# Will this change to a Trainium2 kernel pass its check?

The kernel runs 4 model parts in a row (falcon, t5enc, olmo, t5dec) on the 8 cores of one Trainium2 chip. It is written with Tile and Bass and kept as a source tree under src/, which a build step joins into one file. The check builds it, runs it in the instruction-level simulator with the race detector on, and compares the outputs with a reference. The source before the change passes.

## The change

~~~diff
--- a/src/falcon/ln1.py
+++ b/src/falcon/ln1.py
@@ -3,7 +3,7 @@
 from src.common.exchange import BY_SENDER
 from src.common.norms import moments, root, shifted
 from src.common.pe import transposes
-from src.common.planner import Later, act_us, mm_us
+from src.common.planner import Later, act_us, load_us, mm_us
 from src.common.stream import Load
 from src.falcon.config import EPS
 from src.falcon.start import column
@@ -22,7 +22,6 @@
     def stats(i):
         return scope(lambda: nc.vector.bn_stats(st[:, i, :], x[:, i * 512 : (i + 1) * 512]))
     done = [k.op(f"stats{tag}.{i}", {"dve": (0.6, stats(i))}, [loaded[i], after], prio) for i in range(4)]
-    k.stats[tag] = done[-1]
     ag = k.op(f"aggr{tag}", {"dve": (0.27, scope(lambda: moments(nc, mv[:], st[:])))}, done, prio)
     rs, ready = plan_rstd(k, f"rs{tag}", mv, ag, prio)
     def norm():
@@ -32,7 +31,7 @@
         return nc.vector.tensor_scalar(xn[:], src, mv[:, 0:1], rs[:], ALU.subtract, ALU.mult)
     cost = 0.75 if chunks == KD else 0.07 + chunks * P / 2000.0
     return xn, k.op(f"norm{tag}", {"dve": (cost, scope(norm))}, [ready], prio)
-def plan_turn(k, tag, xn, normed, dst, gains, prio, ways, behind=None):
+def plan_turn(k, tag, xn, normed, dst, gains, prio, ways):
     nc, out, chunks = k.nc, {}, xn.shape[-1]
     per = min(8, chunks)
     scope = lambda emit: k.scoped(f"ln1_{tag}", emit)
@@ -52,8 +51,7 @@
                 nc.vector.tensor_scalar(
                     dst(d), tile[:, d - lo, :], column(k, gains[0], d), column(k, gains[1], d), ALU.mult, ALU.add
                 )
-        deps = [normed, k.ready_ident, behind]
-        t = k.op(f"turn{tag}.{lo}", {"pe": (mm_us(P, per), scope(pe))}, deps, prio, opens=bank)
+        t = k.op(f"turn{tag}.{lo}", {"pe": (mm_us(P, per), scope(pe))}, [normed, k.ready_ident], prio, opens=bank)
         k.turned = t
         half, prev = per // 2, None
         us, emit = {"act": (act_us(P, True), act), "dve": (0.27, dve)}[engine]
@@ -67,9 +65,9 @@
     return out
 class Ln1:
     def __init__(self, k):
-        self.k, self.x, self.loaded, self.share, self.xn = k, {}, {}, {}, {}
+        self.k, self.x, self.loaded, self.share = k, {}, {}, {}
         self.h0 = k.tile("h0", [P, 2, KD, P], key="h")
-        k.x_done, k.x_read, k.stats = {}, [], {}
+        k.x_done, k.x_read = {}, []
     def load_local(self, b, parts, prio):
         k = self.k
         x = self.x[b] = k.tile(f"x{b}", [P, D], key="x", plus=b * 4 * KB)
@@ -87,21 +85,20 @@
         k, nc = self.k, self.k.nc
         early = self.share_load("q", 0, 2, 4, nc.scalar)
         emit = lambda: k.stream.aside([early], nc.scalar)
-        self.loaded["q"] = [k.op("xq", {"act": (0.5, emit)}, [k.ready_pid_act], -0.5, lag=4.5)] * 4
-        self.load_local(1, 1, 0.2)
+        self.loaded["q"] = [k.op("xq", {"act": (0.5, emit)}, [k.ready_pid_act], -0.5, lag=8.5)] * 4
+        k.op("xq.share", {"sp": (load_us(0.5), lambda: None)}, prio=0.3)
         late = self.share_load("h", 4 * KB, 4, 2, nc.sync)
         self.loaded["h"] = [k.load("xh", 0.5, [late], prio=0.5)] * 4
-    def normalize(self, b, after=None):
-        self.xn[b], self.k.x_done[b] = plan_ln1_block(self.k, b, self.x[b], self.loaded[b], b, after=after)
-    def turn(self, b, ways, behind=None):
-        dst, normed = (lambda d: self.h0[:, b, d, :]), self.k.x_done[b]
-        return plan_turn(self.k, b, self.xn[b], normed, dst, ("g_a", "b_a"), b + 0.5, ways, behind)
-    def normalize_share(self, tag, n, into, prio, after, lag, behind=None):
+    def normalize(self, b, ways, after=None):
+        xn, normed = plan_ln1_block(self.k, b, self.x[b], self.loaded[b], b, after=after)
+        self.k.x_done[b] = normed
+        return plan_turn(self.k, b, xn, normed, lambda d: self.h0[:, b, d, :], ("g_a", "b_a"), b + 0.5, ways)
+    def normalize_share(self, tag, n, into, prio, after, lag):
         k = self.k
         xn, normed = plan_ln1_block(k, tag, self.x[tag], self.loaded[tag], prio, chunks=n, after=after)
         own = k.tile("own_" + tag, [P, n, P], key="x_late", plus={"q": 8, "h": 10}[tag] * KB)
         gains = ("g_a" + tag, "b_a" + tag)
-        at = plan_turn(k, tag, xn, normed, lambda d: own[:, d, :], gains, prio, (("s0", "act"),), behind)
+        at = plan_turn(k, tag, xn, normed, lambda d: own[:, d, :], gains, prio, (("s0", "act"),))
         send = lambda: k.ex.exchange("ln1" + tag, into[:], own[:].rearrange("p d t -> p (d t)"), BY_SENDER, group=tag)
         self.share[tag] = k.send(f"send_{tag}", send, list(set(at.values())), prio, lag)
         k.x_read.append(k.settle(f"settle_{tag}", tag, self.share[tag], 22.0, 8.5))
--- a/src/falcon/qkv.py
+++ b/src/falcon/qkv.py
@@ -25,12 +25,15 @@
     size = cols.stop - cols.start
     acc, steps = Later(lambda: k.tagged("acc", (P, 2, 256), name="kq")), []
     step = 4 if size > P else 8
-    for f in range(2):
-        for lo in range(0, KD, step):
+    for lo in range(0, KD, step):
+        for f in range(2):
             def pe(f=f, lo=lo):
                 t = acc.opened()
                 weight, ks = lambda d, f: k.w_qkv[name, d // 8][:, d % 8, block(f)], range(lo, lo + step)
-                project_T(nc, lambda f: t[:, f, :size], weight, rhs, [f], ks, start=lo == 0, stop=lo + step == KD)
+                project_T(
+                    nc, lambda f: t[:, f, :size], weight, rhs, [f], ks, start=(lo, f) == (0, 0),
+                    stop=(lo + step, f) == (KD, 1), skip_group_check=True,
+                )
             needs = [k.ready_w[name, lo // 8], *(deps[d] for d in range(lo, lo + step))]
             steps.append((f"{f}.{lo}", mm_us(size, step), pe, needs))
     first, prev = k.chain(f"{name[2]}{n}", f"qkv{n}", "acc", steps, prio, after)
@@ -67,7 +70,6 @@
         needs = [k.ready_w["w_v", lo // 8], *(deps[d] for d in range(lo, lo + 4))]
         steps.append((lo, mm_us(FC, 4), pe, needs))
     first, prev = k.chain(f"v{b}", f"qkv{b // 2}", bank, steps, prio, after)
-    k.last_pe = prev
     dst, src = k.v[:, b, :, 0:DH], lambda: acc[:].rearrange("p (h e) -> p h e", h=HC)
     return k.op(
         f"v{b}.out",
@@ -81,26 +83,23 @@
     k.k_done, k.q_done, k.v_done = {}, {}, {}
     ln = Ln1(k)
     ln.load_local(0, 2, 0.1)
+    ln.load_local(1, 1, 0.14)
     plan_loads_qkv(k)
     ln.load_shares()
-    place = lambda b: (slice(b * P, (b + 1) * P), lambda d: ln.h0[:, b, d, :])
-    ln.normalize(0)
-    at = ln.turn(0, (("s0", "dve"), ("s1", "act")))
-    k.keep_warm_op("warm_k", 8, [k.turned], 19.9)
+    def project(b, at):
+        cols, src = slice(b * P, (b + 1) * P), lambda d: ln.h0[:, b, d, :]
+        k.k_done[b] = plan_kq(k, b, "w_k", src, cols, at, 20 + b)
+        k.q_done[b] = plan_kq(k, b, "w_q", src, cols, at, 22 + b)
+        k.v_done[b] = plan_v(k, b, src, at, 24 + b, bank=f"s{1 - b}")
+    at = ln.normalize(0, (("s0", "dve"), ("s1", "act")))
+    k.keep_warm_op("warm_k", 24, [k.turned], 19.9)
     k.zero_rest(k.x_done[0])
-    plan_vectors(k, ("b_k", "b_q", "b_v"), 0.5, 0.9, k.ready_ident, at[KD - 1])
-    cols, src = place(0)
-    k.k_done[0] = plan_kq(k, 0, "w_k", src, cols, at, 20)
-    k.q_done[0] = plan_kq(k, 0, "w_q", src, cols, at, 20, k.keep_warm_op("warm_q", 52, [k.last_pe], 20))
-    turned = ln.normalize_share("q", 4, k.h_mid, 0.6, at[0], 11.0, behind=k.last_pe)
-    ln.normalize(1, after=k.stats["q"])
+    plan_vectors(k, ("b_k", "b_q", "b_v"), 0.5, 0.9, k.ready_ident, at[KD - 1], bank="pv")
+    project(0, at)
+    at = ln.normalize(1, (("pv", "dve"), ("pv", "act")))
+    turned = ln.normalize_share("q", 4, k.h_mid, 0.6, at[0], 11.0)
     plan_alibi(k, after=turned)
-    k.v_done[0] = plan_v(k, 0, src, at, 20.5, turned, bank="s0")
-    at = ln.turn(1, (("pv", "dve"), ("pv", "act")), behind=k.last_pe)
-    cols, src = place(1)
-    for name, done in (("w_k", k.k_done), ("w_q", k.q_done)):
-        done[1] = plan_kq(k, 1, name, src, cols, at, 21)
-    k.v_done[1] = plan_v(k, 1, src, at, 21.5, bank="s1")
+    project(1, at)
     ln.normalize_share("h", 8, k.h_in, 2.5, at[0], 15.0)
     for n in (1, 2, 3):
         sent = ln.share["q" if n == 1 else "h"]
--- a/src/falcon/start.py
+++ b/src/falcon/start.py
@@ -1,10 +1,10 @@
 import numpy as np
 from concourse import bass
-from src.common.config import ACTF, ALU, BF16, F32, KD, MASKED, P
+from src.common.config import ACTF, ALU, BF16, D, F32, KD, MASKED, P
 from src.common.constants import fill_below
-from src.common.pe import keep_warm
+from src.common.pe import accumulate, keep_warm
 from src.common.planner import Later, mm_us
-from src.common.stream import Load, on_all
+from src.common.stream import Load, on_all, one_row
 from src.falcon.config import HC, T
 def plan_constants(k):
     nc, op, const = k.nc, k.op, k.const
@@ -17,15 +17,23 @@
     k.ready_zeros = op("zeros", {"dve": (0.2, lambda: const.make("zeros"))}, prio=-2)
     k.ready_ident = op("ident", {"pool": (0.7, lambda: const.make("ident", "minus_half"))}, prio=0)
     k.ready_pid_act = op("pid_act", {"act": (2.3, lambda: k.prog.pid(nc.scalar))}, prio=-1)
-    op("warm_up", {"pe": (7.0, lambda: warm_up(74))}, [k.ready_zeros], prio=-1)
+    op("warm_up", {"pe": (4.8, lambda: warm_up(50))}, [k.ready_zeros], prio=-1)
     pid = op("pid_dve", {"dve": (2.0, lambda: k.prog.pid(nc.vector))}, prio=-1)
     k.vec, k.ready_vec = {}, {}
-    raw = k.tile("ga_ba_raw", [P, 2, KD])
+    raw = k.tile("ga_ba_row", [1, 2, D], key="w_o")
     ab = k.tile("ga_ba", [P, 2, KD], F32)
-    column = lambda name: k.ins[name][:].rearrange("(p n) -> p n", p=P)
-    loads = [Load(raw, column(name), raw[:, i, :]) for i, name in enumerate(("g_a", "b_a"))]
-    loaded = k.load("ga_ba", 0.1, loads, prio=0.12)
-    c = op("ga_ba", {"dve": (0.1, lambda: nc.vector.tensor_copy(ab[:], raw[:]))}, [loaded], 0.1)
+    columns = Later(lambda: k.tagged("pv", (P, 2 * KD), name="ga_ba_t"))
+    def turn():
+        for n in range(2 * KD):
+            row = raw[:, n // KD, n % KD :: KD]
+            out = columns.opened()[:, n : n + 1]
+            accumulate(nc, out, [(row, const.ident[0:1, 0:1])], start=n == 0, stop=n == 2 * KD - 1)
+    def copy():
+        nc.vector.tensor_copy(ab[:].rearrange("p a n -> p (a n)"), columns[:])
+    loads = [Load(raw, one_row(k.ins[name][:]), raw[:, i, :]) for i, name in enumerate(("g_a", "b_a"))]
+    loaded = k.load("ga_ba", 0.02, loads, prio=0.12)
+    t = op("turn_ga_ba", {"pe": (2.2, turn)}, [loaded, k.ready_ident], -0.5, opens="pv")
+    c = op("ga_ba", {"dve": (0.1, copy)}, [t], 0.1, closes=[t])
     _put_vectors(k, ab, ("g_a", "b_a"), KD, c)
     for tag, n in (("q", 4), ("h", 8)):
         own = k.tile("ga_ba_" + tag, [P, 2, n], F32)
@@ -41,7 +49,7 @@
     for i, name in enumerate(names):
         k.vec[name] = (tile[:].rearrange("p a b -> p (a b)"), i * width)
         k.ready_vec[name] = ready
-def plan_vectors(k, names, load_prio, prio, load_after, turn_after):
+def plan_vectors(k, names, load_prio, prio, load_after, turn_after, bank="s1"):
     nc = k.nc
     count = [k.ins[n].shape[0] // P for n in names]
     raw = k.tile("rows_" + names[0], [sum(count), P])
@@ -53,10 +61,10 @@
         loads.append(k.op(name, {"pool": (1.0, emit)}, [load_after], load_prio, lag=3.0))
         k.vec[name] = (out, at)
         at += n
-    turned = Later(lambda: k.tagged("s1", (P, sum(count)), BF16, name="cols_t"))
+    turned = Later(lambda: k.tagged(bank, (P, sum(count)), BF16, name="cols_t"))
     def turn():
         nc.tensor.transpose(turned.open()[:], raw[:], k.const.ident[: sum(count), : sum(count)])
-    t = k.op("turn_" + names[0], {"pe": (0.2, turn)}, [*loads, k.ready_ident, turn_after], prio, opens="s1")
+    t = k.op("turn_" + names[0], {"pe": (0.2, turn)}, [*loads, k.ready_ident, turn_after], prio, opens=bank)
     copy = lambda: nc.vector.tensor_copy(out[:], turned[:])
     c = k.op("cols_" + names[0], {"dve": (0.2, copy)}, [t], prio, closes=[t])
     for name in names:
~~~

## Review

The diff gives ga_ba_row the key "w_o", drops k.stats, the reads of k.last_pe and its assignment in plan_v, and adds skip_group_check and a bank argument. Which lines of src/ name the key w_o, these two attributes, and the flag skip_group_check?

~~~text
$ grep -rnE 'w_o\b|last_pe|k\.stats|skip_group_check|load_us|one_row|plan_vectors|keep_warm_op' src
src/common/stream.py:12:def one_row(vector):
src/common/pe.py:24:        nc.tensor.matmul(out, in_, ident, start=start and n == 0, stop=stop, skip_group_check=True)
src/common/planner.py:10:def load_us(mbytes):
src/common/planner.py:121:        return self.op(name, {"sp": (load_us(mbytes), emit)}, deps, prio, lag=lag, pace=pace)
src/t5dec/config.py:17:        "w_q": cols, "w_k": cols, "w_v": cols, "w_o": cols, "w_cq": cols, "w_ck": cols, "w_cv": cols, "w_co": cols,
src/t5dec/plan.py:3:from src.common.stream import by_rows, one_row
src/t5dec/plan.py:31:    return [st.filled(f"{name}_row", [1, width], one_row(st.ins[name]))]
src/olmo/config.py:16:        "w_q": cols, "w_k": cols, "w_v": cols, "g_qn": (ALL8,), "g_kn": (ALL8,), "w_o": cols, "g_a2": (ALL8,),
src/olmo/plan.py:3:from src.common.stream import Load, one_row
src/olmo/plan.py:38:    loads = [Load(s.grow, one_row(ins[m]), s.grow[:, j, :]) for j, m in enumerate(("g_qn", "g_kn", "g_a2"))]
src/olmo/plan.py:44:    one = s.filled("wo", [P, KD, CW], s.ins["w_o"].rearrange("(h e) n -> e h n", e=E))
src/olmo/attention.py:27:        open_masked(s.nc, ps[:, i * P :], s.const.causal[:, 0, :], s.const.ident[:], skip_group_check=True)
src/olmo/attention.py:31:        accumulate(s.nc, s.sc[i][h][:], [pair], start=False, skip_group_check=True)
src/olmo/ffn.py:11:    return accumulate(s.nc, s.gu[m][:, j, cols], [pair], start=start, stop=k == KD - 1, skip_group_check=True)
src/olmo/spreads.py:25:        accumulate(nc, ps[:, i, :, :], pairs, start=i == 0, skip_group_check=True)
src/falcon/config.py:16:        "w_o": (None, DIE), "b_o": (DIE,),
src/falcon/start.py:14:    k.keep_warm_op = lambda name, count, after, prio: op(
src/falcon/start.py:44:def plan_vectors(k, names, load_prio, prio, load_after, turn_after):
src/falcon/plan.py:7:    w_o=32, mix_in=48,
src/falcon/qkv.py:7:from src.falcon.start import column, plan_alibi, plan_vectors
src/falcon/qkv.py:37:    k.last_pe = prev
src/falcon/qkv.py:70:    k.last_pe = prev
src/falcon/qkv.py:89:    k.keep_warm_op("warm_k", 8, [k.turned], 19.9)
src/falcon/qkv.py:91:    plan_vectors(k, ("b_k", "b_q", "b_v"), 0.5, 0.9, k.ready_ident, at[KD - 1])
src/falcon/qkv.py:94:    k.q_done[0] = plan_kq(k, 0, "w_q", src, cols, at, 20, k.keep_warm_op("warm_q", 52, [k.last_pe], 20))
src/falcon/qkv.py:95:    turned = ln.normalize_share("q", 4, k.h_mid, 0.6, at[0], 11.0, behind=k.last_pe)
src/falcon/qkv.py:96:    ln.normalize(1, after=k.stats["q"])
src/falcon/qkv.py:99:    at = ln.turn(1, (("pv", "dve"), ("pv", "act")), behind=k.last_pe)
src/falcon/qkv.py:121:    plan_vectors(k, ("b_up", "g_m", "b_m"), 8.2, 8.2, k.k_done[2], k.q_done[4])
src/falcon/ln1.py:25:    k.stats[tag] = done[-1]
src/falcon/ln1.py:72:        k.x_done, k.x_read, k.stats = {}, [], {}
src/falcon/oproj.py:17:        return by_blocks(k.ins["w_o"][bass.ds((gi * 4 + xor_index(c, i & 3)) * FC, FC), :])
src/falcon/oproj.py:18:    loads = k.filled_parts("w_o", 8, [P, 2, DC], lambda i: lambda: w_o_rows(i), "w_o")
src/falcon/oproj.py:19:    k.w_o = [one.tile for one in loads]
src/falcon/oproj.py:20:    k.ready_w_o = [k.load(f"w_o{i}", 0.25, [one], prio=1.2, pace=k.k_done[4]) for i, one in enumerate(loads)]
src/falcon/oproj.py:41:            pairs = ((k.mix_in[s][:, i, f, :], k.w_o[i][:, f, :]) for f in range(2))
src/falcon/oproj.py:43:        steps.append((i, mm_us(DC, 2), pe, [arrived, k.ready_w_o[i]]))
src/t5enc/config.py:19:        "w_q": cols, "w_k": cols, "w_v": cols, "pos_bias": (ALL8, None), "w_o": cols, "g_m": (ALL8,),
src/t5enc/plan.py:12:    w_o=76, qt=84, kt=87,
src/t5enc/plan.py:64:    rows = ins["w_o"][:, :].rearrange("(r p j) n -> p r j n", p=P, j=2)
(45 lines in all)
~~~

The grep shows falcon/plan.py line 7 placing w_o at 32, and falcon/oproj.py lines 17-20 as its other holder; load_us is at planner.py line 10. The diff puts ga_ba_row at that key. Which keys lie near 32 in falcon/plan.py, and which PSUM tags are defined?

~~~text
$ cat -n src/falcon/plan.py | sed -n '1,60p'
1	from src.common.arena import X_AT, Plan
2	from src.common.config import KB
3	SBUF = dict(
4	    w_up0=0, w_up1=16,
5	    x_late=0,
6	    h_in=16,
7	    w_o=32, mix_in=48,
8	    h2=64,
9	    x2=80,
10	    mix_src=88,
11	    x=92, xn=100, h=108, w_qkv=124, v=148, ka=153, qa=161, pt=169, mix=181, junk=182,
12	    w_up2=92, w_up3=108,
13	    w_down1=124, w_down2=140, recv=156, part=168, rest=181,
14	)
15	BANKS = dict(acc=(0, 1), s0=(2,), s1=(3,), st=(4,), pv=(6, 7))
16	def plan():
17	    fixed = {name: at * KB for name, at in SBUF.items()}
18	    return Plan({**fixed, "rows": X_AT["t5enc"]}, [(189 * KB, 204 * KB)])
~~~

The w_o grep pointed to planner.py line 10, which defines load_us, and line 121, which returns an op with that cost. How do k.op, opens, closes and scheduling order instructions?

~~~text
$ cat -n src/common/planner.py | sed -n '1,80p'
1	from src.common.config import F32
2	from src.common.order import behind
3	from src.common.program import Layer
4	def mm_us(n, count=1):
5	    return count * max(n / 1950.0 + 0.0005, 0.026)
6	def act_us(n, scaled=False):
7	    return (0.27 if scaled else 0.18) + n / 1200.0
8	def dve_us(n, rate=1):
9	    return 0.07 + n / (960.0 * rate)
10	def load_us(mbytes):
11	    return mbytes / 0.29
12	SEM_US = 0.12
13	class Op:
14	    __slots__ = ("name", "ways", "deps", "prio", "opens", "closes", "lag", "end", "seq", "engine", "last", "pace")
15	    def __init__(self, name, ways, deps, prio, opens, closes, lag, seq, pace):
16	        self.name, self.ways, self.prio, self.lag = name, ways, prio, lag
17	        self.opens = (opens,) if isinstance(opens, str) else opens or ()
18	        self.closes = [c if isinstance(c, tuple) else (c, c.opens[0]) for c in closes]
19	        self.deps = [d for d in (*deps, pace) if d is not None]
20	        self.seq, self.end, self.engine, self.last, self.pace = seq, None, None, None, pace
21	class Planner:
22	    def __init__(self, banks, pace):
23	        self.ops, self.clock, self.draw = [], {}, pace
24	        self.slots = {tag: [0.0] * n for tag, n in banks.items()}
25	        self.turn = {tag: 0 for tag in banks}
26	    def op(self, name, ways, deps=(), prio=0, opens=None, closes=(), lag=SEM_US, pace=None):
27	        one = Op(name, ways, deps, prio, opens, list(closes), lag, len(self.ops), pace)
28	        self.ops.append(one)
29	        return one
30	    def _start(self, o, eng):
31	        ready = 0.0
32	        for d in o.deps:
33	            ready = max(ready, d.end + (d.lag if d.engine != eng else 0.0))
34	        for tag in o.opens:
35	            slot = self.slots[tag][self.turn[tag]]
36	            if slot is None:
37	                return None
38	            ready = max(ready, slot)
39	        return max(ready, self.clock.get(eng, 0.0))
40	    def _pick(self, avail):
41	        first, able = {}, {}
42	        for o in avail:
43	            found = [(s + cost, s, eng) for eng, (cost, _) in o.ways.items() if (s := self._start(o, eng)) is not None]
44	            if found:
45	                _, start, eng = min(found)
46	                able.setdefault(eng, []).append((start, o))
47	                first[eng] = min(first.get(eng, start), start)
48	        assert able, "planner: every available op waits for a PSUM bank, such as " + avail[0].name
49	        eng = min(first, key=first.get)
50	        start, o = min(
51	            ((start, o) for start, o in able[eng] if start <= first[eng] + 0.02), key=lambda so: (so[1].prio, so[1].seq)
52	        )
53	        return o, eng, start
54	    def run(self):
55	        waits, users, avail, held = {}, {}, [], {}
56	        for o in self.ops:
57	            pending = [d for d in o.deps if d.end is None]
58	            for d in pending:
59	                users.setdefault(d, []).append(o)
60	            if pending:
61	                waits[o] = len(pending)
62	            else:
63	                avail.append(o)
64	        self.ops = []
65	        while avail:
66	            o, eng, start = self._pick(avail)
67	            avail.remove(o)
68	            for tag in o.opens:
69	                turn = self.turn[tag]
70	                held[o, tag], self.slots[tag][turn] = turn, None
71	                self.turn[tag] = (turn + 1) % len(self.slots[tag])
72	            cost, emit = o.ways[eng]
73	            o.engine, o.end = eng, start + cost
74	            self.clock[eng] = o.end
75	            o.last = emit()
76	            if o.pace:
77	                self.draw(o.last, o.pace.last)
78	            for opener, tag in o.closes:
79	                assert (opener, tag) in held, f"planner: {o.name} closes {opener.name}, which holds no bank"
80	                self.slots[tag][held.pop((opener, tag))] = o.end + SEM_US
~~~

plan.py line 7 places w_o at 32 and mix_in at 48; line 15 gives acc two banks, s0 and s1 one each, pv two. The diff feeds accumulate and project_T one start flag over several output regions. How does common/pe.py (named in the grep) pass start, stop and skip_group_check on?

~~~text
$ cat -n src/common/pe.py | sed -n '1,60p'
1	from src.common.config import KD, P
2	def accumulate(nc, out, pairs, start=True, stop=True, then=None, **how):
3	    pairs = list(pairs)
4	    for n, (lhsT, rhs) in enumerate(pairs):
5	        last = nc.tensor.matmul(
6	            out, lhsT=lhsT, rhs=rhs, start=start and n == 0, stop=stop and n == len(pairs) - 1, **how
7	        )
8	        if then:
9	            then(last)
10	    return last
11	def project_T(nc, out, weight, x, ms=range(2), ks=range(KD), **how):
12	    for m in ms:
13	        last = accumulate(nc, out(m), ((weight(k, m), x(k)) for k in ks), **how)
14	    return last
15	def keep_warm(nc, n, ps, zeros, width=512, **how):
16	    how = {"start": True, "stop": True, **how}
17	    for _ in range(n):
18	        nc.tensor.matmul(ps, zeros[:, 0:P], zeros[:, 0:width], **how)
19	def transposes(nc, pairs, ident):
20	    for out, in_ in pairs:
21	        nc.tensor.transpose(out, in_, ident)
22	def turns(nc, pairs, ident, start=True, stop=True):
23	    for n, (out, in_) in enumerate(pairs):
24	        nc.tensor.matmul(out, in_, ident, start=start and n == 0, stop=stop, skip_group_check=True)
25	def slots(x):
26	    return x.rearrange("t (d k) -> t k d", k=KD)
27	def turn_slots(nc, views, x, ident):
28	    for n, view in enumerate(views):
29	        transposes(nc, ((view[:, i, :], slots(x)[:, 8 * n + i, :]) for i in range(8)), ident)
30	def split_copy(nc, out, ps, first):
31	    if first:
32	        nc.vector.tensor_copy(out=out[:, 0:first, :], in_=ps[:, 0:first, :])
33	    if first < out.shape[1]:
34	        nc.scalar.copy(out[:, first:, :], ps[:, first:, :])
35	def column_to_all(nc, ps, terms, ident, **how):
36	    return accumulate(nc, ps, ((term.broadcast_to([term.shape[0], P]), ident) for term in terms), **how)
37	def row_to_all(nc, ps, row, ones):
38	    return accumulate(nc, ps, [(ones[0:1, :], row)])
39	def row_to_columns(nc, ps, rows, ones):
40	    n = rows.shape[1]
41	    for k in range(n):
42	        accumulate(nc, ps[:, k : k + 1], [(rows[:, k, :], ones[0:1, 0:1])], start=k == 0, stop=k == n - 1)
~~~

planner.py lines 30-53 show that an op waits while the slot whose turn it is, in a tag that it opens, is unclosed, and line 48 asserts that some available op can start. How do lines 81 on deal with leftover ops, chain, settle and send?

~~~text
$ cat -n src/common/planner.py | sed -n '81,160p'
81	            for u in users.get(o, ()):
82	                waits[u] -= 1
83	                if not waits[u]:
84	                    del waits[u]
85	                    avail.append(u)
86	        assert not waits, "planner: unreachable ops, such as " + next(iter(waits)).name
87	class Later:
88	    def __init__(self, make):
89	        self.make, self.tile = make, None
90	    def open(self):
91	        self.tile = self.make()
92	        return self.tile
93	    def opened(self):
94	        return self.open() if self.tile is None else self.tile
95	    def __getitem__(self, key):
96	        return self.tile[key]
97	class Planned(Layer):
98	    def __init__(self, prog, name, plan, tags):
99	        super().__init__(prog, name, plan)
100	        pace = lambda later, earlier: behind(self.tc, later, earlier, "pacing")
101	        self.planner = Planner({tag: len(order) for tag, order in tags.items()}, pace)
102	        self.planner.clock["sp"] = 0.9
103	        self.op = self.planner.op
104	        self.turns = {tag: self.banks(order) for tag, order in tags.items()}
105	    def tagged(self, tag, shape, dtype=F32, name=None):
106	        return self.turns[tag].next(list(shape), dtype, name or tag)
107	    def scoped(self, scope, emit):
108	        def run():
109	            with self.nc.named_scope(scope):
110	                return emit()
111	        return run
112	    def chain(self, name, scope, tag, steps, prio, after=None):
113	        first = prev = None
114	        for step, us, emit, deps in steps:
115	            ways, opens = {"pe": (us, self.scoped(scope, emit))}, None if first else tag
116	            prev = self.op(f"{name}.{step}", ways, [prev or after, *deps], prio, opens=opens)
117	            first = first or prev
118	        return first, prev
119	    def load(self, name, mbytes, loads, deps=(), prio=0, pace=None, lag=2.3, parts=False):
120	        emit = lambda: (self.stream.load_parts if parts else self.stream.load)(loads)
121	        return self.op(name, {"sp": (load_us(mbytes), emit)}, deps, prio, lag=lag, pace=pace)
122	    def send(self, name, emit, deps, prio, lag):
123	        return self.op(name, {"pool": (0.5, self.scoped(name, emit))}, deps, prio, lag=lag)
124	    def exchange(self, name, plan, group, zones, deps, prio, lag):
125	        def emit():
126	            self.ex.send(plan, group)
127	            self.ex.arrive(name, zones)
128	        return self.send(name, emit, deps, prio, lag)
129	    def settle(self, name, group, sent, us, prio):
130	        a = self.op(name + ".wait", {name: (us, lambda: None)}, [sent], lag=0.0)
131	        return self.op(name, {"pool": (0.1, self.scoped(name, lambda: self.ex.settle(group)))}, [a], prio)
~~~

The grep shows falcon/qkv.py lines 37, 70, 94, 95, 96, 99 and 121 around the change. What do plan_kq, plan_v and their bank uses look like in full?

~~~text
$ cat -n src/falcon/qkv.py | sed -n '8,87p'
8	def plan_loads_qkv(k):
9	    nc, k.w_qkv, k.ready_w = k.nc, {}, {}
10	    for n, (name, prio, parts) in enumerate((("w_k", 0.15, 2), ("w_q", 0.35, 1), ("w_v", 0.4, 1))):
11	        size, loads = KD // parts, []
12	        for part in range(parts):
13	            src = by_rows(k.ins[name][:, :])[:, part * size : (part + 1) * size, :]
14	            one = k.filled(f"{name}_sb{part}", [P, size, FC], src, key="w_qkv", plus=(8 * n + 4 * part) * KB)
15	            loads.append((one.tile, k.load(f"{name}{part}", 1.0 / parts, [one], prio=prio)))
16	        for half in range(2):
17	            w, op = loads[half * parts // 2]
18	            k.w_qkv[name, half] = w if parts == 2 else w[:, 8 * half : 8 * half + 8, :]
19	            k.ready_w[name, half] = op
20	    k.v = k.tile("v", [P, NB, HC, DH + 1])
21	    k.op("v_ones", {"dve": (0.1, lambda: nc.vector.memset(k.v[:, :, :, DH], 1.0))}, prio=0)
22	def plan_kq(k, n, name, rhs, cols, deps, prio, after=None):
23	    nc = k.nc
24	    bias, dst = {"w_k": ("b_k", k.ka), "w_q": ("b_q", k.qa)}[name]
25	    size = cols.stop - cols.start
26	    acc, steps = Later(lambda: k.tagged("acc", (P, 2, 256), name="kq")), []
27	    step = 4 if size > P else 8
28	    for f in range(2):
29	        for lo in range(0, KD, step):
30	            def pe(f=f, lo=lo):
31	                t = acc.opened()
32	                weight, ks = lambda d, f: k.w_qkv[name, d // 8][:, d % 8, block(f)], range(lo, lo + step)
33	                project_T(nc, lambda f: t[:, f, :size], weight, rhs, [f], ks, start=lo == 0, stop=lo + step == KD)
34	            needs = [k.ready_w[name, lo // 8], *(deps[d] for d in range(lo, lo + step))]
35	            steps.append((f"{f}.{lo}", mm_us(size, step), pe, needs))
36	    first, prev = k.chain(f"{name[2]}{n}", f"qkv{n}", "acc", steps, prio, after)
37	    k.last_pe = prev
38	    halves = [(e, slice(64 * e, 64 * e + 64)) for e in range(2)]
39	    def act(f):
40	        for e, r in halves:
41	            last = nc.scalar.activation(dst[r, f, e, cols], acc[r, f, :size], ACTF.Identity, bias=column(k, bias, f)[r])
42	        return last
43	    def dve(f):
44	        for e, r in halves:
45	            last = nc.vector.tensor_scalar(dst[r, f, e, cols], acc[r, f, :size], column(k, bias, f)[r], None, ALU.add)
46	        return last
47	    def out(name, fs, deps, closes=()):
48	        run = lambda one: lambda: [one(f) for f in fs][-1]
49	        ways = {
50	            "act": (2 * len(fs) * act_us(size, True), k.scoped(f"qkv{n}", run(act))),
51	            "dve": (2 * len(fs) * (0.15 + dve_us(size)), k.scoped(f"qkv{n}", run(dve))),
52	        }
53	        if n < 2:
54	            del ways["dve"]
55	        return k.op(name, ways, [*deps, k.ready_vec[bias], *k.zeroed], 9, closes=closes)
56	    if n < 2:
57	        half = out(f"{name[2]}{n}.out0", (0,), [prev])
58	        return out(f"{name[2]}{n}.out1", (1,), [prev, half], [first])
59	    return out(f"{name[2]}{n}.out", (0, 1), [prev], [first])
60	def plan_v(k, b, lhs, deps, prio, after=None, bank="acc"):
61	    nc = k.nc
62	    acc, steps = Later(lambda: k.tagged(bank, (P, FC), name="v_acc")), []
63	    for lo in range(0, KD, 4):
64	        def pe(lo=lo):
65	            pairs = ((lhs(d), k.w_qkv["w_v", d // 8][:, d % 8, :]) for d in range(lo, lo + 4))
66	            accumulate(nc, acc.opened()[:], pairs, start=lo == 0, stop=lo + 4 == KD)
67	        needs = [k.ready_w["w_v", lo // 8], *(deps[d] for d in range(lo, lo + 4))]
68	        steps.append((lo, mm_us(FC, 4), pe, needs))
69	    first, prev = k.chain(f"v{b}", f"qkv{b // 2}", bank, steps, prio, after)
70	    k.last_pe = prev
71	    dst, src = k.v[:, b, :, 0:DH], lambda: acc[:].rearrange("p (h e) -> p h e", h=HC)
72	    return k.op(
73	        f"v{b}.out",
74	        {
75	            "act": (act_us(FC), k.scoped(f"qkv{b // 2}", lambda: nc.scalar.copy(dst, src()))),
76	            "dve": (0.06 + dve_us(FC), k.scoped(f"qkv{b // 2}", lambda: nc.vector.tensor_copy(dst, src()))),
77	        },
78	        [prev], 9, closes=[first],
79	    )
80	def plan_ln1_qkv(k):
81	    k.k_done, k.q_done, k.v_done = {}, {}, {}
82	    ln = Ln1(k)
83	    ln.load_local(0, 2, 0.1)
84	    plan_loads_qkv(k)
85	    ln.load_shares()
86	    place = lambda b: (slice(b * P, (b + 1) * P), lambda d: ln.h0[:, b, d, :])
87	    ln.normalize(0)
~~~

qkv.py lines 26-36 show the old order, f outside lo, one start per f, in a [P, 2, 256] F32 tile; the change sets one start per tile, as row_to_columns does. Hazards: start flag scope, the tile at key w_o, pv, s0 and s1 bank order, xn reuse, lost load order. How are keyed tiles created and released?

~~~text
$ grep -rnE 'def (tile|filled|filled_parts|_place|release|free|next|banks|load|load_parts|aside|behind|at|take)\b|tile_pool|release|overlap|\bplus\b|add_dep|one_row|def __(init|enter|exit)__.*plan' src/common
src/common/arena.py:35:    def next(self, shape, dtype=F32, name="turn"):
src/common/arena.py:42:    def tile(self, plan, name, shape, dtype=BF16, key=None, plus=0, bufs=1):
src/common/arena.py:44:        at = plan.place(key or name, size * bufs) + plus
src/common/stream.py:12:def one_row(vector):
src/common/stream.py:24:    def load(self, loads, *, depth=RING, desc=None, gate=(), after=None):
src/common/stream.py:31:    def load_parts(self, loads):
src/common/stream.py:36:    def aside(self, loads, queue):
src/common/order.py:4:def behind(tc, later, earlier, reason):
src/common/program.py:32:    def __init__(self, prog, name, plan):
src/common/program.py:38:    def tile(self, name, shape, dtype=BF16, **how):
src/common/program.py:43:    def filled(self, name, shape, src, out=None, **how):
src/common/program.py:46:    def filled_parts(self, name, count, shape, src, key=None):
src/common/program.py:47:        place = lambda n: {} if key is None else dict(key=key, plus=n * size_of(shape, BF16))
src/common/program.py:55:    def banks(self, order):
src/common/planner.py:98:    def __init__(self, prog, name, plan, tags):
src/common/planner.py:119:    def load(self, name, mbytes, loads, deps=(), prio=0, pace=None, lag=2.3, parts=False):
~~~

The grep shows tile at arena.py line 42 placing by key plus offset, and next at line 35 for bank turns. The lines did not yet show a release. Does arena.py track who held the bytes at 32 KB before w_o, and how does next rotate banks?

~~~text
$ cat -n src/common/arena.py | sed -n '1,70p'
1	from concourse import mybir
2	from src.common.config import BF16, F32, KB, P
3	SBUF_BYTES = 212_480
4	BANK, BANKS = 2048, 8
5	CONST_AT = 209_792
6	X_AT = {"t5enc": 32 * KB, "olmo": 140 * KB, "olmo own": 31 * KB, "t5dec": 128 * KB}
7	def size_of(shape, dtype):
8	    size = mybir.dt.size(dtype)
9	    for n in shape[1:]:
10	        size *= n
11	    return -(-size // 32) * 32
12	class Plan:
13	    def __init__(self, fixed, small, banks=()):
14	        self.fixed, self.free, self.placed = fixed, [list(stretch) for stretch in small], {}
15	        self.banks = dict(banks)
16	        self.asked = set()
17	    def check(self):
18	        entries = {*self.fixed, *(("bank", name) for name in self.banks)}
19	        assert self.asked >= entries, entries - self.asked
20	    def leave(self, n):
21	        self.free[n][0] = self.free[n][1]
22	    def place(self, key, size):
23	        self.asked.add(key)
24	        if key in self.fixed:
25	            return self.fixed[key]
26	        if key not in self.placed:
27	            stretch = next((s for s in self.free if s[0] + size <= s[1]), None)
28	            assert stretch, f"no {size} bytes left for {key}: {self.free}"
29	            self.placed[key] = stretch[0]
30	            stretch[0] += size
31	        return self.placed[key]
32	class Banks:
33	    def __init__(self, arena, order):
34	        self.arena, self.order, self.turn = arena, list(order), 0
35	    def next(self, shape, dtype=F32, name="turn"):
36	        index = self.order[self.turn % len(self.order)]
37	        self.turn += 1
38	        return self.arena.bank(f"{name}_b{index}", index, shape, dtype)
39	class Arena:
40	    def __init__(self, sbuf, psum):
41	        self.sbuf, self.psum = sbuf, psum
42	    def tile(self, plan, name, shape, dtype=BF16, key=None, plus=0, bufs=1):
43	        size = size_of(shape, dtype)
44	        at = plan.place(key or name, size * bufs) + plus
45	        assert shape[0] <= P and at + size * bufs <= SBUF_BYTES, (name, at, size)
46	        return self.sbuf.tile(list(shape), dtype, name=name, offset=at, bufs=bufs)
47	    def bank(self, name, index, shape, dtype=F32):
48	        assert index * BANK + size_of(shape, dtype) <= BANKS * BANK, (name, index)
49	        return self.psum.tile(list(shape), dtype, name=name, offset=BANK * index)
~~~

arena.py lines 42-49 show offsets without release there, and lines 35-38 show next rotating banks per opening; plan.py line 18 also puts key rows at 32 KB, since arena.py line 6 gives 32 KB for t5enc. In what order are falcon's tiles, plan stages and the run made?

~~~text
$ grep -rnE '\.run\(|plan_[a-z0-9_]+\(|k\.tile\(|filled(_parts)?\(|"rows"|"pv"|bank=|"st"|"s[01]"' src/falcon
src/falcon/stages.py:18:    k.h_mid = k.tile("h_mid", [P, 8, KD // 4 * P], key="h", plus=8 * KB)
src/falcon/stages.py:19:    k.h_in = k.tile("h_in", [P, 8, KD // 2 * P])
src/falcon/stages.py:20:    k.mix_in = [k.tile(f"mix_in{s}", [P, 8, 2, P], key="mix_in", plus=s * 4 * KB) for s in range(NS)]
src/falcon/stages.py:21:    k.h2 = [k.tile(f"h2_{s}", [P, 4, 4, P], key="h2", plus=s * 4 * KB) for s in range(NS)]
src/falcon/stages.py:22:    k.st2 = [k.tile(f"st2_{s}", [P, 4, 6], F32) for s in range(NS)]
src/falcon/stages.py:24:    plan_constants(k)
src/falcon/stages.py:25:    plan_zero_scores(k)
src/falcon/stages.py:26:    plan_ln1_qkv(k)
src/falcon/stages.py:27:    plan_loads_o(k)
src/falcon/stages.py:28:    k.junk = [(k.tile(f"junk{n}", [P, 512], key="junk", plus=n * KB), None) for n in range(2)]
src/falcon/stages.py:29:    mix_src = [k.tile(f"mix_src{s}", [P, 2, 2, P], key="mix_src", plus=s * KB) for s in range(NS)]
src/falcon/stages.py:30:    mixed = [plan_attention(k, j, mix_src[j // 2]) for j in range(NB)]
src/falcon/stages.py:31:    sent = [plan_exchange_mix(k, s, mix_src[s], mixed[2 * s : 2 * s + 2]) for s in range(NS)]
src/falcon/stages.py:32:    stats = [plan_o_proj(k, s, sent[s]) for s in range(NS)]
src/falcon/stages.py:33:    k.h2_in = [plan_ln2(k, s, stats[s]) for s in range(NS)]
src/falcon/stages.py:35:    plan_load_w_up(k, 0, k.x_read, 1.3, pace=k.k_done[4])
src/falcon/stages.py:36:    plan_load_w_up(k, 2, [*k.x2_ready, k.x_done[1]], 1.4, pace=k.k_done[4])
src/falcon/stages.py:37:    plan_load_w_up(k, 3, qkv(0) + qkv(2), 1.5, pace=k.k_done[4])
src/falcon/stages.py:38:    plan_load_w_up(k, 1, qkv(4) + qkv(6), 1.6)
src/falcon/stages.py:43:        plan_up(k, s, [k.h2_in[s], k.o_done[2]], after)
src/falcon/stages.py:44:    plan_load_w_down(k, 1, qkv(6), 1.7, pace=k.hid_ready[1][1])
src/falcon/stages.py:45:    plan_load_w_down(k, 2, mixed, 1.8)
src/falcon/stages.py:46:    plan_load_w_down(k, 3, k.up_read[3][0:1], 1.9)
src/falcon/stages.py:47:    plan_load_w_down(k, 0, k.up_read[3][1:2], 2.0)
src/falcon/stages.py:48:    k.planner.run()
src/falcon/stages.py:51:    k.rows = [k.tile(f"rows{s}", [P, 8, DC], key="rows", plus=s * 8 * KB) for s in range(NS)]
src/falcon/stages.py:52:    k.final = [k.tile(f"final{s}", [P, DC], key="mix_src", plus=s * KB) for s in range(NS - 1)]
src/falcon/stages.py:54:    k.recv = [k.tile(f"recv{s}", [P, 3, DC], key="recv", plus=s * 3 * KB) for s in range(NS)]
src/falcon/stages.py:58:        for lo, width, ready in plan_down(k, s):
src/falcon/stages.py:60:                plan_rows_to_all(k, s, ready)
src/falcon/stages.py:62:                plan_rows_to_rank0(k, s, lo, width, ready)
src/falcon/stages.py:63:    k.planner.run()
src/falcon/down.py:13:def plan_down(k, s):
src/falcon/down.py:14:    rest = k.tile(f"rest{s}", [P, DC], F32, key="rest", plus=s * 2 * KB)
src/falcon/down.py:19:        bank, cut, columns = ("acc", "s0", "acc", "s1")[n % 4], slice(lo, lo + width), range(lo, lo + width, P)
src/falcon/down.py:21:            bank = "pv" if lo < 2 * P else "acc"
src/falcon/down.py:24:            got.update(dict.fromkeys(columns, _plan_other(k, s, i, cut, bank, rest, so_far)))
src/falcon/down.py:26:            done.append((lo, width, _plan_own(k, s, cut, bank, rest, so_far)))
src/falcon/down.py:31:def _plan_own(k, s, cut, bank, rest, so_far):
src/falcon/down.py:42:def _plan_other(k, s, i, cut, bank, rest, so_far):
(147 lines in all)
~~~

stages.py lines 24-27 and 48 show plan_constants, then plan_loads_o, which creates w_o at oproj.py line 18, and the run only afterwards, so w_o is created before any ga_ba_row access is emitted. What do the docs say of overlapping placed tiles and the reach of a start flag?

~~~text
$ grep -rnE 'offset=|[Oo]verlap|released|still (live|in use)|pending.zero|start=True|zero region|skip_group' docs
(library or docs, not printed)
~~~

02-tile.md line 48 says placed tiles may overlap and that a first write gets waits; 06-advanced-details.md line 154 says that on TRN2 a start resets the written bits of the destination's 2 KiB bank, in the 32-partition quadrants that it writes. From the ln1.py hunks: where do xn and x of 0, 1, q and h lie?

~~~text
$ cat -n src/falcon/ln1.py | sed -n '10,87p'
10	def plan_rstd(k, name, mv, after, prio):
11	    nc, out, ve = k.nc, k.tile(name, [P, 1], F32), k.tile(name + "_ve", [P, 1], F32)
12	    a = k.op(name + "_ve", {"dve": (0.1, lambda: shifted(nc.vector, ve[:], mv[:, 1:2], 1.0, EPS))}, [after], prio)
13	    power = lambda: root(nc, out[:], ve[:], k.const.minus_half[:, 0:1])
14	    return out, k.op(name, {"pool": (0.6, power)}, [a, k.ready_ident], prio)
15	def plan_ln1_block(k, tag, x, loaded, prio, chunks=KD, after=None):
16	    nc = k.nc
17	    st = k.tile("ln1_st", [P, 4, 6], F32, bufs=2)
18	    mv = k.tile("ln1_mv", [P, 2], F32, bufs=2)
19	    key, plus = {0: ("xn", 0), 1: ("xn", 4 * KB), "q": ("x_late", 12 * KB), "h": ("x_late", 14 * KB)}[tag]
20	    xn = k.tile(f"xn_{tag}", [P, P, chunks], key=key, plus=plus)
21	    scope = lambda emit: k.scoped(f"ln1_{tag}", emit)
22	    def stats(i):
23	        return scope(lambda: nc.vector.bn_stats(st[:, i, :], x[:, i * 512 : (i + 1) * 512]))
24	    done = [k.op(f"stats{tag}.{i}", {"dve": (0.6, stats(i))}, [loaded[i], after], prio) for i in range(4)]
25	    k.stats[tag] = done[-1]
26	    ag = k.op(f"aggr{tag}", {"dve": (0.27, scope(lambda: moments(nc, mv[:], st[:])))}, done, prio)
27	    rs, ready = plan_rstd(k, f"rs{tag}", mv, ag, prio)
28	    def norm():
29	        src = x[:].rearrange("p (a b) -> p a b", b=KD)
30	        if chunks < KD:
31	            src = src[:, :, bass.ds((k.prog.pid(nc.vector) % (KD // chunks)) * chunks, chunks)]
32	        return nc.vector.tensor_scalar(xn[:], src, mv[:, 0:1], rs[:], ALU.subtract, ALU.mult)
33	    cost = 0.75 if chunks == KD else 0.07 + chunks * P / 2000.0
34	    return xn, k.op(f"norm{tag}", {"dve": (cost, scope(norm))}, [ready], prio)
35	def plan_turn(k, tag, xn, normed, dst, gains, prio, ways, behind=None):
36	    nc, out, chunks = k.nc, {}, xn.shape[-1]
37	    per = min(8, chunks)
38	    scope = lambda emit: k.scoped(f"ln1_{tag}", emit)
39	    for n, (bank, engine) in enumerate(ways):
40	        lo = n * per
41	        tile = Later(lambda bank=bank: k.tagged(bank, (P, per, P), BF16, name="ln1_t"))
42	        def pe(lo=lo, tile=tile):
43	            t = tile.open()
44	            transposes(nc, ((t[:, i, :], xn[:, :, lo + i]) for i in range(per)), k.const.ident[:])
45	        def act(first, lo=lo, tile=tile):
46	            for d in range(first, first + half):
47	                nc.scalar.activation(
48	                    dst(d), tile[:, d - lo, :], ACTF.Identity, bias=column(k, gains[1], d), scale=column(k, gains[0], d)
49	                )
50	        def dve(first, lo=lo, tile=tile):
51	            for d in range(first, first + half):
52	                nc.vector.tensor_scalar(
53	                    dst(d), tile[:, d - lo, :], column(k, gains[0], d), column(k, gains[1], d), ALU.mult, ALU.add
54	                )
55	        deps = [normed, k.ready_ident, behind]
56	        t = k.op(f"turn{tag}.{lo}", {"pe": (mm_us(P, per), scope(pe))}, deps, prio, opens=bank)
57	        k.turned = t
58	        half, prev = per // 2, None
59	        us, emit = {"act": (act_us(P, True), act), "dve": (0.27, dve)}[engine]
60	        for first in (lo, lo + half):
61	            prev = k.op(
62	                f"evac{tag}.{first}", {engine: (half * us, scope(lambda emit=emit, first=first: emit(first)))},
63	                [t, k.ready_vec[gains[0]], prev], prio, closes=[t] if first > lo else (),
64	            )
65	            for d in range(first, first + half):
66	                out[d] = prev
67	    return out
68	class Ln1:
69	    def __init__(self, k):
70	        self.k, self.x, self.loaded, self.share, self.xn = k, {}, {}, {}, {}
71	        self.h0 = k.tile("h0", [P, 2, KD, P], key="h")
72	        k.x_done, k.x_read, k.stats = {}, [], {}
73	    def load_local(self, b, parts, prio):
74	        k = self.k
75	        x = self.x[b] = k.tile(f"x{b}", [P, D], key="x", plus=b * 4 * KB)
76	        ops = []
77	        for i in range(parts):
78	            c = slice(i * D // parts, (i + 1) * D // parts)
79	            one = Load(x, k.ins["x"][b * P : (b + 1) * P, c], x[:, c])
80	            ops.append(k.load(f"x{b}.{i}", 0.5 / parts, [one], prio=prio, parts=parts > 1))
81	        self.loaded[b] = [ops[i * parts // 4] for i in range(4)]
82	    def share_load(self, tag, plus, first, per, engine):
83	        k = self.k
84	        x = self.x[tag] = k.tile(f"x{tag}", [P, D], key="x_late", plus=plus)
85	        return Load(x, lambda: k.ins["x"][bass.ds((k.prog.pid(engine) // per + first) * P, P), :])
86	    def load_shares(self):
87	        k, nc = self.k, self.k.nc
~~~

ln1.py lines 17-18 give ln1_st and ln1_mv two buffers each, so q now likely follows 0 and h likely follows 1. The docs grep pointed to 02-tile.md line 48. Is a placed tile's wait set by creation or by emitted writes, as the w_o and ln1_st hazards need?

~~~text
$ cat -n docs/trainium-docs/programming-models/02-tile.md | sed -n '30,68p'
(library or docs, not printed)
~~~

02-tile.md line 48 answers that the wait follows tiles written earlier on the same bytes, so emitted writes decide rather than creation; line 62 warns of a deadlock at the compile when a single instruction reads from one tile and writes to another that shares its bytes. Does the check accept the changed kernel with its w_o, ln1_st, start-flag and bank orders?

## Verdict

1. The change places ga_ba_row at w_o (plan.py:7), turns it on PE through a pv bank, interleaves f under lo in plan_kq with one start flag, and normalizes block 1 before share q.
2. w_o: oproj.py:18 creates it before the run (stages.py:27, 48), but oproj.py:20 paces its loads on k_done[4]; 02-tile.md:48 makes a tile's first write wait for the last use of the tiles written before it on the same bytes. Row loads and turn are likely emitted long before.
3. Start flag: the tile of qkv.py:26 spans one 2048-byte bank; by 06-advanced-details.md:154 a start on TRN2 resets the written bits of that bank in the 32-partition quadrants that it writes, so f=1 may begin with start false. The new turn() in start.py fills ga_ba_t in the one-start pattern of pe.py:39-42.
4. Banks: pv holds two; turn_ga_ba has prio -0.5 and is likely emitted before turn1, whose evacuations need ga_ba (ln1.py:63). The two new pv openings, turn_ga_ba and the turn of plan_vectors for b_k, have closers in the diff; the two of turn1, on pv before the change too, close at ln1.py:63.
5. ln1_st and ln1_mv: two buffers (ln1.py:17-18). Share h follows norm1 through at[0]. Share q likely reuses buffer 0 after evac1, with norm0 before that only by the planner's likely order.
6. The buffer order in step 5 weighs most; x0 loads first and norm0 has prio 0, so it likely holds. Still open, weighed as small: qkv.py, stream.py's ring and start.py were not read beyond the lines printed above.

Forecast: passes.

## The check

~~~text
tile_stack_falcon_t5_olmo_t5dec.py: 50 modules, 3270 lines
Relative error of output 0 in the simulator: 4.741e-03
Relative error of output 1 in the simulator: 6.352e-03
Relative error of output 2 in the simulator: 7.200e-03
Relative error of output 3 in the simulator: 8.164e-03
1 passed
~~~

## What the pass rests on

The kernel passed with all four errors at or below 8.164e-03, so the change is accepted; the run did not show why. The start flag in plan_kq is set once for a bank that now holds two interleaved sums. Does a start for each f spoil the f=0 sums?

The single start at (lo, f) == (0, 0) guards the partial sum of f=0. Both halves of the kq tile lie in one 2048-byte bank, and 06-advanced-details.md line 154 says that on TRN2 a start resets the written bits of the destination's bank in the 32-partition quadrants that it writes. With a start at lo == 0 for each f, the start of f=1 falls between the first and second step of f=0. The next step of f=0 then overwrites instead of adding, so the k and q rows of f=0 lose their first step and the outputs should be wrong.

~~~diff
--- a/src/falcon/qkv.py
+++ b/src/falcon/qkv.py
@@ -31,7 +31,7 @@
                 t = acc.opened()
                 weight, ks = lambda d, f: k.w_qkv[name, d // 8][:, d % 8, block(f)], range(lo, lo + step)
                 project_T(
-                    nc, lambda f: t[:, f, :size], weight, rhs, [f], ks, start=(lo, f) == (0, 0),
+                    nc, lambda f: t[:, f, :size], weight, rhs, [f], ks, start=lo == 0,
                     stop=(lo + step, f) == (KD, 1), skip_group_check=True,
                 )
             needs = [k.ready_w[name, lo // 8], *(deps[d] for d in range(lo, lo + step))]
~~~

Wrong values: the build and run likely finish without a race report, and the comparison with the reference likely fails with a relative error far above the passing 8.164e-03 in at least one output.

~~~text
tile_stack_falcon_t5_olmo_t5dec.py: 50 modules, 3270 lines
Relative error of output 0 in the simulator: 3.202e-01
Relative error of output 1 in the simulator: 3.543e-01
Relative error of output 2 in the simulator: 3.960e-01
Relative error of output 3 in the simulator: 4.174e-01
E   AssertionError: relative error 3.201932e-01 > 2e-2 in output 0
E   assert 0.3201931672724505 < 0.02
1 failed
~~~

## Why

In src/falcon/qkv.py, the changed plan_kq alternates f=0 and f=1 in one kq tile of 2048 bytes per partition, with a single start at (lo, f) == (0, 0). According to 06-advanced-details.md, a start on TRN2 clears the written bits, not the data, of the 2 KiB bank holding the destination, across the 32-partition quadrants written, then overwrites; without it, a clear bit means overwriting, a set one adding. The changed kernel passed; with start=lo == 0 for each f, f=1 started amid the f=0 sum, and output 0 failed at 3.202e-01 against 2e-2. The runs do not isolate the ga_ba_row placement, the pv order or the ln1 buffers.

In these versions, the kernel held where no start fell inside another f's unfinished sum in the kq tile, and failed where one did.

Read before the verdict: src/falcon/plan.py:1-60, src/common/planner.py:1-80, src/common/pe.py:1-60, src/common/planner.py:81-160, src/falcon/qkv.py:8-87, src/common/arena.py:1-70, src/falcon/ln1.py:10-87, docs/trainium-docs/programming-models/02-tile.md:30-68.
